# Will this change to a Trainium2 kernel pass its check?

The kernel runs 3 model parts in a row (loftr, citri, dsdec) on the 8 cores of one Trainium2 chip. It is written with Tile and Bass and kept as a source tree under src/, which a build step joins into one file. The check builds it, runs it in the instruction-level simulator with the race detector on, and compares the outputs with a reference. The source before the change passes.

## The change

~~~diff
--- a/src/citri/plan.py
+++ b/src/citri/plan.py
@@ -1,12 +1,12 @@
 WUP, WDOWN, WSQ, WEX = 4, 6, 7, 8
 DENSE = (
-    "ones10 vc2 diag wup wdown wsq wex vr3 vc3 csb cs turn ub mu2 c2 c2q rs3 gb2 hid2 wq3 wkv wuk lat0 lat1 lat2 lat3 lat4 lat5 lat5 rot qs "
+    "ones10 vc2 diag wup wdown wsq wex vr3 vc3 csb cs turn ub mu2 c2 c2q rs3 gb2 hid2 wq3 wkv wuk lat0 lat1 lat2 lat3 lat4 lat5 rot qs "
     "qpad whose "
 )
 PAIR = (
-    "ident gb2 h3p hidp psend wup wdown wgate wupg wuk wukT lat0 lat1 latT "
+    "ident gb2 h3p hidp psend wup wdown wgate wupg wuk wukT lat0 lat1 lat2 latT "
 )
 DOWN = (
-    "ident y0o vc2 hid2 precv wdown yT ysum ysb wsq lat2 lat3 lat4 lat5 latT "
+    "ones5 ident y0o vc2 hid2 precv wdown yT ysum ysb wsq lat3 lat4 lat5 latT "
 )
 
--- a/src/common/arena.py
+++ b/src/common/arena.py
@@ -12,7 +12,7 @@
     return out, base
 CONST = [
     ("ident", [128, 128], BF), ("ones5", [128, 128], BF), ("ones10", [128, 128], BF), ("ones11", [128, 128], BF),
-    ("e0", [128, 182], BF), ("edge", [128, 4], F32), ("eps", [128, 2], F32), ("brow", [128, 4, 512], BF),
+    ("e0", [128, 182], BF), ("edge", [128, 4], F32), ("eps", [128, 4], F32), ("brow", [128, 4, 512], BF),
     ("vr1", [8, 128], BF), ("vr1b", [20, 128], BF), ("vc1", [128, 28], F32), ("vr2", [88, 128], BF), ("vr2b", [57, 128], BF), ("vc2", [128, 145], F32),
     ("vr3", [32, 128], BF), ("vc3", [128, 32], F32), ("turn", [64, 64], BF), ("gc", [6, 512], BF), ("whose", [96, 2, 6], BF), ("cs", [64, 2], F32), ("csb", [64, 2], BF),
 ]
--- a/src/common/consts.py
+++ b/src/common/consts.py
@@ -1,19 +1,20 @@
+import math
 import concourse.bass as bass
 import numpy as np
 from src.common.ops import AF, OP
-from src.loftr.config import ROWS
+from src.loftr.config import EPS, EPS_MIX, ROWS, SMALL
 from src.common import transposes
 def fixed(k, n):
     nc, a = k.nc, k.a
     for t, v in ((a.ones5[:], 1 / 512), (a.brow[:], 0.0), (a.e0[:], 0.0)):
         nc.vector.memset(t, v).then_inc(k.dve, 1)
     nc.vector.wait_ge(k.dve, n.dve + 3)
-    for t, v in ((a.e0[0:1, :], 1.0), (a.eps[:, 0:1], 1e-5), (a.eps[:, 1:2], 1e-6)):
+    for t, v in ((a.e0[0:1, :], 1.0), *((a.eps[:, i:i + 1], v) for i, v in enumerate((EPS, EPS_MIX, EPS_MIX * SMALL, math.log(SMALL))))):
         nc.vector.memset(t, v).then_inc(k.dve, 1)
     nc.gpsimd.memset(a.ident[:], 0.0).then_inc(k.pool, 1)
     nc.gpsimd.wait_ge(k.pool, n.pool + 1)
     nc.gpsimd.affine_select(out=a.ident[:], in_=a.ident[:], compare_op=OP.not_equal, fill=1.0, base=0, pattern=[[-1, 128]], channel_multiplier=1).then_inc(k.pool, 1)
-    return n._replace(dve=n.dve + 6, pool=n.pool + 2)
+    return n._replace(dve=n.dve + 8, pool=n.pool + 2)
 def means(k, n):
     for t, v in ((k.a.ones10[:], 1 / 1024), (k.a.ones11[:], 1 / 2048)):
         k.nc.vector.memset(t, v).then_inc(k.dve, 1)
--- a/src/loftr/config.py
+++ b/src/loftr/config.py
@@ -1,5 +1,5 @@
 D, HEADS, HD, HID = 512, 8, 64, 1024
-EPS, EPS_MIX = 1e-5, 1e-6
+EPS, EPS_MIX, SMALL = 1e-5, 1e-6, 2.0 ** -20
 ROWS = ((0, 128, 6, 6), (128, 22, 5, 5), (150, 32, 0, 0))
 NP = 182
 TILES = ((0, 128), (128, 54))
--- a/src/loftr/query.py
+++ b/src/loftr/query.py
@@ -1,6 +1,6 @@
 from src.common import stream
 from src.common.ops import AF, OP
-from src.loftr.config import NP
+from src.loftr.config import NP, SMALL
 from src.loftr.plan import WQ
 from src.common.gemm import block, product
 def project(k, n):
@@ -34,9 +34,9 @@
             ins.then_inc(k.pe, 1)
         den = a.neg[:, h, 0:2 * NP]
         nc.scalar.wait_ge(k.pe, n.pe + 2 * h + 1)
-        nc.scalar.activation(out=den, in_=a.f32(3 + h)[:, 0:2 * NP], func=AF.Ln, bias=a.eps[:, 1:2]).then_inc(k.act, 1)
+        nc.scalar.activation(out=den, in_=a.f32(3 + h)[:, 0:2 * NP], func=AF.Ln, scale=SMALL, bias=a.eps[:, 2:3]).then_inc(k.act, 1)
         nc.scalar.wait_ge(k.act, n.act + 2 * h + 1)
-        nc.scalar.activation(out=den, in_=den, func=AF.Exp, scale=-1.0).then_inc(k.act, 1)
+        nc.scalar.activation(out=den, in_=den, func=AF.Exp, scale=-1.0, bias=a.eps[:, 3:4]).then_inc(k.act, 1)
         nc.vector.wait_ge(k.pe, n.pe + 2 * h + 2)
         nc.vector.wait_ge(k.act, n.act + 2 * h + 2)
         nc.vector.tensor_tensor(a.mixT[:, 2 * h:2 * h + 2, :].rearrange("p b c -> p (b c)"), a.f32(1 + h)[:, 0:2 * NP], den, OP.mult).then_inc(k.dve, 1)
--- a/src/schedule.py
+++ b/src/schedule.py
@@ -82,7 +82,7 @@
     with section(k, "pair", "01234567", plan2.PAIR):
         n = vectors.pads(k, n)
         n = cache.keys(k, n, 4)
-        n = cache.latents(k, n, 0, ((5, 6, 0), (7, 4, 0)))
+        n = cache.latents(k, n, 0, ((5, 6, 0), (7, 4, 0), (5, 6, 2)))
         n = up.run(k, n, False)
         n = down.partial(k, n)
         close(k, n, "pair")
@@ -95,7 +95,8 @@
     with section(k, "down", "01234567", plan2.DOWN, ("gate", 3, a.e2s[:])):
         n = down.own(k, n)
         n = gate.squeeze(k, n, k.mark.gate)
-        n = cache.latents(k, n, 2, ((3, 4, 0), (5, 6, 0), (1, 2, 0), (7, 4, 2)))
+        n = cache.latents(k, n, 3, ((3, 4, 0), (5, 6, 0), (1, 2, 0)))
+        consts.warm(k, 7, 16)
         close(k, n, "down")
     return n
 def third(k, n):
~~~

## Review

The change moves latents lat2 from section down to section pair, adds a warm call, and widens eps to four columns. How does schedule.py order the sections and their contents?

~~~text
$ cat -n src/schedule.py | sed -n '1,80p'
1	from src.citri import conv, down, gate, pair, up
2	from src.citri import load as load2
3	from src.citri import norm as norm2
4	from src.citri import out as out2
5	from src.citri import plan as plan2
6	from src.common import consts, rows, stream
7	from src.common.kernel import START
8	from src.common.sections import close, section, solo
9	from src.dsdec import cache, context, final, latent, scores, vectors, weights
10	from src.dsdec import down as down3
11	from src.dsdec import load as load3
12	from src.dsdec import mlp as mlp3
13	from src.dsdec import oproj as oproj3
14	from src.dsdec import plan as plan3
15	from src.dsdec import query as query3
16	from src.loftr import kv, load, mlp, norm, oproj, out, query, state
17	from src.loftr import plan as plan1
18	def first(k):
19	    with section(k, "state", "01234567", plan1.STATE, ("state", 4, k.a.ssend[:])):
20	        load.start(k)
21	        n = consts.fixed(k, START)
22	        k.nc.tensor.wait_ge(k.dve, 1)
23	        consts.warm(k, 3, 60)
24	        n = h = norm.first(k, n)
25	        n = p = kv.project(k, n, 0, h)
26	        n = h = norm.second(k, n)
27	        n = kv.counts(k, n)
28	        n = kv.activate(k, n, 0, p.pe)
29	        n = p = kv.project(k, n, 1, h)
30	        n = kv.activate(k, n, 1, p.pe)
31	        n = kv.state(k, n, k.mark.state)
32	        n = query.project(k, n)
33	        n = load2.taps(k, n)
34	        n = load2.columns(k, n)
35	        n = load.columns(k, n)
36	        n = consts.means(k, n)
37	        n = state.blank(k, n)
38	        consts.warm(k, 3, 24)
39	        close(k, n, "state")
40	    return n
41	def second(k, n):
42	    a = k.a
43	    with section(k, "dense", "01234567", plan1.DENSE + plan2.DENSE,
44	                 ("h3", 1, a.h3[:]), ("y0r", 1, a.y0r[:])):
45	        stream.behind(k, 1)
46	        n = vectors.columns(k, n)
47	        n = mlp.bias(k, n)
48	        n = norm2.bias(k, n)
49	        n = conv.diagonals(k, n, range(8))
50	        n = state.total(k, n)
51	        n = query.mix(k, n)
52	        n = o = oproj.run(k, n)
53	        n = mlp.norm(k, n)
54	        n = mlp.up(k, n)
55	        n = vectors.turn(k, n)
56	        n = mlp.down(k, n)
57	        stream.run(k, plan1.WMUP, load.weights(k, "w_mup", "w_mdown"))
58	        stream.run(k, plan2.WUP, load2.second(k, o.pe))
59	        n = conv.edges(k, n)
60	        load3.latent(k)
61	        n = c = conv.run(k, n)
62	        n = r = out.turn(k, n)
63	        n = vectors.blank(k, n)
64	        n = norm2.run(k, n, c.pe)
65	        k.nc.vector.wait_ge(k.dve, n.dve)
66	        k.nc.vector.nop().then_inc(k.mark.h3, 1)
67	        n = up.run(k, n, True)
68	        n = out.copy(k, n, r.pe)
69	        k.nc.vector.wait_ge(k.dve, n.dve)
70	        k.nc.vector.nop().then_inc(k.mark.y0r, 1)
71	        stream.run(k, plan3.WQ, load3.second(k))
72	        close(k, n, "dense")
73	    k.tc.no_sync_barrier()
74	    return n
75	def half(k, n):
76	    a = k.a
77	    pair.norm(k)
78	    with solo(k, "rows0", k.y0[:, :], a.y0r[:]):
79	        rows.send(k, out.places(k, k.y0), k.far.y0, k.sent.y0)
80	        k.nc.gpsimd.nop().then_inc(k.mark.rows0, 1)
~~~

The printed lines end at line 80, before sections pair and down. What stands before and after the two latents calls, and what follows section down?

~~~text
$ cat -n src/schedule.py | sed -n '80,150p'
80	        k.nc.gpsimd.nop().then_inc(k.mark.rows0, 1)
81	    k.tc.no_sync_barrier()
82	    with section(k, "pair", "01234567", plan2.PAIR):
83	        n = vectors.pads(k, n)
84	        n = cache.keys(k, n, 4)
85	        n = cache.latents(k, n, 0, ((5, 6, 0), (7, 4, 0)))
86	        n = up.run(k, n, False)
87	        n = down.partial(k, n)
88	        close(k, n, "pair")
89	    k.tc.no_sync_barrier()
90	    pair.parts(k, n)
91	    with solo(k, "y0", k.y0[:, :], k.a.y0r[:]):
92	        rows.keep(k, out.places(k, k.y0), k.own.y0)
93	        rows.landed(k, k.y0, k.far.y0, 3, (k.own.y0, 48), k.mark.y0)
94	    rows.store(k, k.y0, k.outs[0])
95	    with section(k, "down", "01234567", plan2.DOWN, ("gate", 3, a.e2s[:])):
96	        n = down.own(k, n)
97	        n = gate.squeeze(k, n, k.mark.gate)
98	        n = cache.latents(k, n, 2, ((3, 4, 0), (5, 6, 0), (1, 2, 0), (7, 4, 2)))
99	        close(k, n, "down")
100	    return n
101	def third(k, n):
102	    a = k.a
103	    with section(k, "gate", "01234567", plan3.GATE, ("kvs", 1, a.kvs[:]), ("qs", 2, a.qs[:])):
104	        stream.behind(k, 2)
105	        stream.run(k, plan3.WGATE, load3.third(k))
106	        n = gate.excite(k, n)
107	        n = o = out2.own(k, n)
108	        consts.warm(k, 0, 22)
109	        n = gate.forward(k, n)
110	        n = query3.norm(k, n)
111	        n = q = query3.project(k, n, k.mark.kvs)
112	        n = query3.absorb(k, n, k.mark.qs)
113	        for sem, value in ((k.act, q.act), (k.dve, q.dve), (k.mark.qs, 2)):
114	            k.nc.tensor.wait_ge(sem, value)
115	        n = d = out2.rest(k, n)
116	        n = cache.rotary(k, n, (7, 3, 4))
117	        n = out2.turn(k, n, o.pool, d.dve)
118	        close(k, n, "gate")
119	    return n
120	def fourth(k, n):
121	    with section(k, "attend", "01234567", plan3.ATTEND, ("mixs", 1, k.a.mixs[:])):
122	        stream.behind(k, 3)
123	        stream.run(k, plan3.WUV, load3.fourth(k))
124	        n = p = scores.pack(k, n)
125	        n = final.blank(k, n)
126	        k.nc.tensor.wait_ge(k.act, p.act)
127	        k.nc.tensor.wait_ge(k.dve, p.dve)
128	        n = a = scores.scores(k, n, 0, 1)
129	        n = b = scores.scores(k, n, 1, 1)
130	        n = latent.run(k, n)
131	        k.nc.tensor.wait_ge(k.dve, n.dve)
132	        n = c = scores.scores(k, n, 0, 0)
133	        n = d = scores.scores(k, n, 1, 0)
134	        shifted = []
135	        for t, counts in enumerate(((a.pe, c.pe), (b.pe, d.pe))):
136	            n = weights.shift(k, n, t, counts)
137	            shifted.append(n.dve)
138	        scaled = []
139	        for t in range(2):
140	            n = w = weights.powers(k, n, t, shifted[t])
141	            n = weights.divide(k, n, t, w.act)
142	            n = weights.new(k, n, t)
143	            scaled.append(n.dve)
144	        for t in range(2):
145	            n = weights.turn(k, n, t, scaled[t])
146	        n = context.context(k, n)
147	        n = context.mix(k, n, k.mark.mixs)
148	        consts.warm(k, 3, 24)
149	        close(k, n, "attend")
150	    return n
~~~

latents comes from cache of src.dsdec (schedule.py line 9); section down holds own, squeeze and latents in that order. How does latents use its first argument, its bank triples and its waits?

~~~text
$ cat -n src/dsdec/cache.py | sed -n '1,60p'
1	from src.common import stream
2	from src.dsdec.plan import LAT, ROT, WUK
3	from src.common import transposes
4	def keys(k, n, bank):
5	    nc, a = k.nc, k.a
6	    stream.wait(nc.tensor, k, WUK)
7	    transposes.turn(k, bank, ((a.wuk[:, c, h, :], h * 512 + c * 128) for h in range(2) for c in range(4))).then_inc(k.pe, 1)
8	    nc.vector.wait_ge(k.pe, n.pe + 1)
9	    nc.vector.tensor_copy(a.wukT[:].rearrange("p h c -> p (h c)"), a.bf(bank)).then_inc(k.dve, 1)
10	    return n._replace(pe=n.pe + 1, dve=n.dve + 1)
11	def latents(k, n, first, banks):
12	    nc, a = k.nc, k.a
13	    for i, (*pair, left) in enumerate(banks):
14	        b = first + i
15	        for h in range(2):
16	            bank = a.bf(pair[h])
17	            nc.tensor.wait_ge(*((k.dve, n.dve + left) if h else (k.act, n.act + left)))
18	            if h == 0:
19	                stream.wait(nc.tensor, k, LAT + b)
20	            cols = [slice(128 * (2 * h + c), 128 * (2 * h + c) + 128) for c in range(2)]
21	            transposes.turn(k, pair[h], ((a.lat[b][:, j, cols[c]], c * 512 + j * 128) for c in range(2) for j in range(4))).then_inc(k.pe, 1)
22	            engine, copy, sem = ((nc.scalar, nc.scalar.copy, k.act), (nc.vector, nc.vector.tensor_copy, k.dve))[h]
23	            engine.wait_ge(k.pe, n.pe + 2 * i + h + 1)
24	            src = bank.rearrange("p (c s) -> p c s", c=2)
25	            for s, at in ((0, 0), (1, 257)):
26	                copy(a.latT[:, b, 2 * h:2 * h + 2, at:at + 256], src[:, :, s * 256:s * 256 + 256]).then_inc(sem, 1)
27	    m = len(banks)
28	    return n._replace(pe=n.pe + 2 * m, act=n.act + 2 * m, dve=n.dve + 2 * m)
29	def rotary(k, n, banks):
30	    nc, a = k.nc, k.a
31	    stream.wait(nc.tensor, k, ROT)
32	    for i in range(3):
33	        bank = a.bf(banks[i])
34	        transposes.turn(k, banks[i], ((a.rot[:, 2 * i + b, j, :], b * 512 + j * 128) for b in range(2) for j in range(4))).then_inc(k.pe, 1)
35	        engine, copy, sem = ((nc.scalar, nc.scalar.copy, k.act) if i == 1 else (nc.vector, nc.vector.tensor_copy, k.dve))
36	        engine.wait_ge(k.pe, n.pe + i + 1)
37	        src = bank[0:64, :].rearrange("p (b s) -> p b s", b=2)
38	        for s, at in ((0, 0), (1, 257)):
39	            copy(a.rotT[:, 2 * i:2 * i + 2, at:at + 256], src[:, :, s * 256:s * 256 + 256]).then_inc(sem, 1)
40	    return n._replace(pe=n.pe + 3, act=n.act + 2, dve=n.dve + 4)
~~~

Lines 13 to 28 of cache.py show that a bank's reuse waits on act and dve counts and each lat tile waits on stream slot LAT+b. How does stream.py number, queue and wait for the loads?

~~~text
$ cat -n src/common/stream.py | sed -n '1,50p'
1	from src.common.kernel import RING
2	def run(k, first, loads):
3	    sp = k.nc.sync
4	    for i, (out, src, credits) in enumerate(loads, first):
5	        if i >= RING:
6	            sp.wait_ge(k.ring[i % RING], 16 * (i // RING))
7	        for sem, value in credits:
8	            sp.wait_ge(sem, value)
9	        sp.dma_start(out=out, in_=src).then_inc(k.ring[i % RING], 16)
10	def landed(k, i):
11	    return k.ring[i % RING], 16 * (i // RING + 1)
12	def wait(engine, k, i):
13	    engine.wait_ge(*landed(k, i))
14	def release(k):
15	    k.tc.no_sync_barrier()
16	    k.nc.gpsimd.nop().then_inc(k.go, 1)
17	    k.tc.no_sync_barrier()
18	def behind(k, i):
19	    k.nc.sync.wait_ge(k.go, i)
~~~

stream.py lines 4 to 9 show loads issued in order on nc.sync, with credits waited before each and a ring of RING semaphores. Which lines of src/ set RING, LAT and WUK, and call release and behind?

~~~text
$ grep -rnE 'RING|\bLAT\b|WUK|ROT\b|WSQ|release\(|behind\(|stream\.(run|wait|landed)' src
src/citri/down.py:10:    stream.wait(nc.tensor, k, WDOWN)
src/citri/gate.py:2:from src.citri.plan import WEX, WSQ
src/citri/gate.py:14:    stream.wait(nc.tensor, k, WSQ)
src/citri/gate.py:28:    stream.wait(nc.tensor, k, WEX)
src/citri/plan.py:1:WUP, WDOWN, WSQ, WEX = 4, 6, 7, 8
src/citri/up.py:16:        ready = [[(k.dve, n.dve - 7 + i), stream.landed(k, WUP + i // 4)] if own and o == 0 else [] for i in range(8)]
src/schedule.py:45:        stream.behind(k, 1)
src/schedule.py:57:        stream.run(k, plan1.WMUP, load.weights(k, "w_mup", "w_mdown"))
src/schedule.py:58:        stream.run(k, plan2.WUP, load2.second(k, o.pe))
src/schedule.py:71:        stream.run(k, plan3.WQ, load3.second(k))
src/schedule.py:104:        stream.behind(k, 2)
src/schedule.py:105:        stream.run(k, plan3.WGATE, load3.third(k))
src/schedule.py:122:        stream.behind(k, 3)
src/schedule.py:123:        stream.run(k, plan3.WUV, load3.fourth(k))
src/schedule.py:154:    stream.release(k)
src/schedule.py:158:    stream.release(k)
src/schedule.py:161:    stream.release(k)
src/schedule.py:173:    stream.release(k)
src/schedule.py:175:        stream.behind(k, 4)
src/schedule.py:176:        stream.run(k, plan3.WDOWN, load3.sixth(k))
src/common/stream.py:1:from src.common.kernel import RING
src/common/stream.py:5:        if i >= RING:
src/common/stream.py:6:            sp.wait_ge(k.ring[i % RING], 16 * (i // RING))
src/common/stream.py:9:        sp.dma_start(out=out, in_=src).then_inc(k.ring[i % RING], 16)
src/common/stream.py:11:    return k.ring[i % RING], 16 * (i // RING + 1)
src/common/stream.py:14:def release(k):
src/common/stream.py:18:def behind(k, i):
src/common/kernel.py:7:RING = 8
src/common/kernel.py:19:        self.ring = [tc.alloc_semaphore(f"ring{i}") for i in range(RING)]
src/loftr/query.py:8:    stream.wait(nc.tensor, k, WQ)
src/loftr/mlp.py:30:    stream.wait(nc.tensor, k, WMUP)
src/loftr/mlp.py:44:    stream.wait(nc.tensor, k, WMDOWN)
src/loftr/load.py:31:    stream.run(k, WQ, weights(k, "w_q", "w_o"))
src/loftr/oproj.py:14:    stream.wait(nc.tensor, k, WO)
src/dsdec/down.py:7:        stream.wait(nc.tensor, k, WDOWN + o)
src/dsdec/query.py:26:    stream.wait(nc.tensor, k, WQ)
src/dsdec/config.py:1:TOK, OWN, HEADS, C, ROT = 48, 6, 16, 512, 64
src/dsdec/mlp.py:28:        stream.wait(nc.tensor, k, load)
src/dsdec/plan.py:1:WQ, WUK, LAT, ROT, WGATE, WUV, WO, WUP, WDOWN = 9, 10, 11, 17, 18, 19, 23, 24, 25
src/dsdec/cache.py:2:from src.dsdec.plan import LAT, ROT, WUK
(45 lines in all)
~~~

The grep gave RING 8, LAT 11 and load3.second on the stream from WQ, so lat2 is slot 13, but not its credits. In dsdec/load.py, what do latent and second load, with what credits?

~~~text
$ cat -n src/dsdec/load.py | sed -n '1,70p'
1	def cache(k, b):
2	    return k.a.lat[b][:], k.ins["dsdec_lat_past"][b].rearrange("(p j) c -> p j c", p=128), ()
3	def columns_of(k, tile, name):
4	    return tile[:, :, 0:352], k.ins["dsdec_w_" + name].rearrange("(b p) c -> p b c", p=128), ()
5	def values(k, b):
6	    return k.a.wuv[b][:], k.ins["dsdec_w_uv"].rearrange("(b p) h e -> p b (h e)", p=128)[:, b], ()
7	def second(k):
8	    a, ins = k.a, k.ins
9	    return [(a.wq3[:], ins["dsdec_w_q"].rearrange("(b p) c -> p b c", p=128), ()), (a.wuk[:], ins["dsdec_w_uk"].rearrange("(b p) h e -> p b h e", p=128), ()),
10	            *(cache(k, b) for b in range(6)), (a.rot[:], ins["dsdec_rot_past"].rearrange("b (p j) c -> p b j c", p=128), ())]
11	def latent(k):
12	    k.nc.scalar.dma_start(out=k.a.wkv[:], in_=k.ins["dsdec_w_kv"].rearrange("(b p) c -> p b c", p=128)).then_inc(k.small.latent, 16)
13	def third(k):
14	    return [columns_of(k, k.a.wgate, "gate")]
15	def fourth(k):
16	    return [*(values(k, b) for b in range(4)), (k.a.wo3[:], k.ins["dsdec_w_o"].rearrange("(b p) c -> p b c", p=128), ()), columns_of(k, k.a.wupg, "up")]
17	def sixth(k):
18	    w = k.ins["dsdec_w_down"].rearrange("(r i) c -> i r c", r=8)
19	    t = k.a.wdown3[:].rearrange("p (r o) c -> p r o c", o=3)
20	    return [*((t[:, :, o, :], w[128 * o:128 * o + 128], ()) for o in range(2)), (t[0:96, :, 2, :], w[256:352], ())]
~~~

The loads of second carry empty credits, so lat2 comes in order as slot 13. The change also widens eps: how does arena.py place each tile?

~~~text
$ cat -n src/common/arena.py | sed -n '1,80p'
1	from src.common.ops import BF, F32
2	BASE, END = 16640, 229344
3	BANKS = 8
4	def lay(base, *items):
5	    out = {}
6	    for name, shape, dtype in items:
7	        size = 4 if dtype == F32 else 2
8	        for n in shape[1:]:
9	            size *= n
10	        out[name] = (base, shape, dtype)
11	        base += -(-size // 32) * 32
12	    return out, base
13	CONST = [
14	    ("ident", [128, 128], BF), ("ones5", [128, 128], BF), ("ones10", [128, 128], BF), ("ones11", [128, 128], BF),
15	    ("e0", [128, 182], BF), ("edge", [128, 4], F32), ("eps", [128, 2], F32), ("brow", [128, 4, 512], BF),
16	    ("vr1", [8, 128], BF), ("vr1b", [20, 128], BF), ("vc1", [128, 28], F32), ("vr2", [88, 128], BF), ("vr2b", [57, 128], BF), ("vc2", [128, 145], F32),
17	    ("vr3", [32, 128], BF), ("vc3", [128, 32], F32), ("turn", [64, 64], BF), ("gc", [6, 512], BF), ("whose", [96, 2, 6], BF), ("cs", [64, 2], F32), ("csb", [64, 2], BF),
18	]
19	ACT1 = [
20	    ("x", [128, 2, 512], BF), ("xh", [128, 2, 512], BF), ("st1", [128, 2, 6], F32), ("mv1", [128, 2, 2], F32), ("rs1", [128, 2], F32),
21	    ("hT", [128, 4, 182], BF), ("neg", [128, 2, 512], F32), ("ek", [128, 2, 512], BF), ("kk", [128, 2, 512], BF), ("vv", [128, 2, 4, 129], BF),
22	    ("ssend", [128, 4, 65], BF), ("sall", [128, 8, 260], BF), ("sn", [128, 4, 128], BF), ("sd", [128, 4, 128], BF),
23	    ("qT", [128, 4, 182], BF), ("mixT", [128, 4, 182], BF), ("x1b", [128, 4, 182], BF), ("c1", [128, 4, 182], BF), ("c1q", [128, 4, 182], BF),
24	    ("mu1", [128, 182], F32), ("rs2", [128, 182], F32), ("h2", [128, 4, 183], BF), ("gb1", [128, 8], F32), ("hid1", [128, 8, 182], BF),
25	]
26	KEEP = [("y0c", [128, 4, 182], BF), ("y0o", [128, 4, 160], BF), ("y0r", [128, 2, 512], BF)]
27	ACT2 = [
28	    ("ub", [128, 8, 128], BF), ("c2", [128, 8, 128], BF), ("c2q", [128, 8, 128], BF), ("mu2", [128, 128], F32), ("rs3", [128, 128], F32), ("h3", [128, 8, 129], BF), ("gb2", [128, 8], F32), ("h3p", [128, 8, 129], BF),
29	    ("hid2", [128, 8, 128], BF), ("hidp", [128, 8, 128], BF), ("precv", [128, 8, 128], BF), ("yT", [128, 8, 128], BF), ("ysum", [128, 8], F32), ("ysb", [128, 8], BF),
30	    ("e2s", [128, 73], BF), ("e2r", [128, 8, 73], BF), ("sq", [128, 4], F32), ("sqb", [128, 1], BF), ("gl", [128, 3, 8], F32),
31	    ("y1T", [128, 8, 128], BF), ("y1r", [128, 1024], BF),
32	]
33	ACT3 = [
34	    ("x3f", [128, 8, 48], F32), ("x3", [128, 8, 48], BF), ("x3q", [128, 8, 48], BF), ("xg", [128, 16, 48], BF), ("r3", [128, 48], F32), ("r3c", [48, 1], F32),
35	    ("qn", [128, 2, 48], BF), ("qr", [64, 2, 48], BF), ("qs", [128, 8, 10, 6], BF), ("qall", [128, 8, 10, 6], BF), ("qpad", [128, 5, 6, 32], BF),
36	    ("kvs", [48, 72], BF), ("kvall", [6, 8, 72], BF), ("latn", [6, 576], BF), ("lsq", [6, 4], F32), ("krt", [64, 6], BF),
37	    ("P", [96, 2, 513], BF), ("smx", [96, 2, 8], F32), ("PT", [128, 2, 4, 96], BF), ("pn", [96, 2, 6], BF), ("PTn", [6, 2, 96], BF), ("ctxT", [128, 4, 96], BF),
38	    ("y2T", [128, 16, 48], BF), *((f"y2r{q}", [48, 512], BF) for q in range(4)), ("rotT", [64, 6, 513], BF),
39	]
40	PSEND = [("psend", [128, 8, 128], BF)]
41	ACT3B = [
42	    ("mixs", [128, 16, 6], BF), ("mixall", [128, 8, 96], BF), ("os", [128, 2, 48], BF), ("oall", [128, 8, 96], BF),
43	    ("xn", [128, 16, 48], F32), ("xnq", [128, 16, 48], BF), ("xg2", [128, 16, 48], BF), ("r4", [128, 48], F32),
44	    ("gt", [128, 3, 48], F32), ("tt", [128, 3, 48], F32), ("ut", [128, 3, 48], F32), ("hid3", [128, 3, 48], BF), ("fs", [128, 96], BF),
45	]
46	W1 = [("wk", [128, 4, 512], BF), ("wv", [128, 4, 512], BF), ("wq", [128, 4, 512], BF), ("wo", [128, 4, 512], BF)]
47	W1B = [("wdown", [128, 8, 1024], BF)]
48	W1C = [("wo3", [128, 16, 256], BF), ("hidall", [128, 8, 144], BF), ("fall", [128, 8, 96], BF)]
49	W2 = [("wmup", [128, 4, 1024], BF), ("wmdown", [128, 8, 512], BF)]
50	W2B = [("wgate", [128, 16, 384], BF)]
51	W3 = [("wup", [128, 8, 1024], BF)]
52	W3B = [(f"wuv{b}", [128, 2048], BF) for b in range(4)]
53	W4 = [("wupg", [128, 16, 384], BF)]
54	DIAG = [("diag", [128, 8, 11, 128], BF)]
55	DIAGB = [("latT", [128, 6, 4, 513], BF)]
56	OWN = [("wq3", [128, 16, 384], BF), ("wsq", [128, 8, 128], BF), ("wex", [128, 1024], BF), *((f"lat{b}", [128, 4, 512], BF) for b in range(6)), ("rot", [128, 6, 4, 64], BF),
57	       ("wkv", [128, 16, 72], BF), ("wuk", [128, 4, 2, 128], BF), ("wukT", [128, 2, 512], BF)]
58	LATE = [("wdown3", [128, 24, 256], BF)]
59	def plan():
60	    spots, marks = {}, {}
61	    def put(mark, base, items, room=None):
62	        got, end = lay(base, *items)
63	        assert room is None or end <= base + room, (mark, end - base, room)
64	        spots.update(got)
65	        marks[mark] = end
66	        return end
67	    a = put("const", BASE, CONST)
68	    b = max(put("act1", a, ACT1), put("act3", a, ACT3))
69	    put("psend", a, PSEND)
70	    c = put("keep", b, KEEP)
71	    d = put("act2", c, ACT2)
72	    put("act3b", c, ACT3B, 12832)
73	    e = put("w1", d, W1)
74	    put("w1b", d, W1B, e - d)
75	    put("w1c", d, W1C, e - d)
76	    f = put("w2", e, W2)
77	    put("w2b", e, W2B, f - e)
78	    h = put("w3", f, W3)
79	    put("w3b", f, W3B, h - f)
80	    f = put("w4", h, W4)
~~~

Line 11 rounds each tile up to 32 bytes, so eps at 2 columns (8 bytes) and 4 columns (16 bytes) fills the same slot. How do consts.py fixed and warm count, and what orders warm's writes?

~~~text
$ cat -n src/common/consts.py | sed -n '1,30p'
1	import concourse.bass as bass
2	import numpy as np
3	from src.common.ops import AF, OP
4	from src.loftr.config import ROWS
5	from src.common import transposes
6	def fixed(k, n):
7	    nc, a = k.nc, k.a
8	    for t, v in ((a.ones5[:], 1 / 512), (a.brow[:], 0.0), (a.e0[:], 0.0)):
9	        nc.vector.memset(t, v).then_inc(k.dve, 1)
10	    nc.vector.wait_ge(k.dve, n.dve + 3)
11	    for t, v in ((a.e0[0:1, :], 1.0), (a.eps[:, 0:1], 1e-5), (a.eps[:, 1:2], 1e-6)):
12	        nc.vector.memset(t, v).then_inc(k.dve, 1)
13	    nc.gpsimd.memset(a.ident[:], 0.0).then_inc(k.pool, 1)
14	    nc.gpsimd.wait_ge(k.pool, n.pool + 1)
15	    nc.gpsimd.affine_select(out=a.ident[:], in_=a.ident[:], compare_op=OP.not_equal, fill=1.0, base=0, pattern=[[-1, 128]], channel_multiplier=1).then_inc(k.pool, 1)
16	    return n._replace(dve=n.dve + 6, pool=n.pool + 2)
17	def means(k, n):
18	    for t, v in ((k.a.ones10[:], 1 / 1024), (k.a.ones11[:], 1 / 2048)):
19	        k.nc.vector.memset(t, v).then_inc(k.dve, 1)
20	    return n._replace(dve=n.dve + 2)
21	def warm(k, bank, count):
22	    for i in range(count):
23	        k.nc.tensor.matmul(k.a.f32(bank)[:, 0:128], k.a.ones5[:], k.a.ones5[:], start=True, stop=True)
24	def edges(k, engine, pid):
25	    table = np.ones((8, 128, 4), np.float32)
26	    own = np.zeros(256, np.float32)
27	    for first, count, before, after in ROWS:
28	        own[first + before:first + count - after] = 1
29	    table[:, :, 0], table[:, :, 1] = own[:128], own[128:]
30	    table[0, :, 2] = 0
~~~

With the change, fixed raises its own dve count by 8, matching three plus five memsets, and warm issues plain matmuls into a bank without any wait. Which counts does squeeze wait on in section down, before warm?

~~~text
$ cat -n src/citri/gate.py | sed -n '1,60p'
1	from src.citri.config import NEXT, VEC
2	from src.citri.plan import WEX, WSQ
3	from src.common import exchange, stream
4	from src.common.ops import AF, AX, OP, spread
5	from src.common.gemm import product
6	def squeeze(k, n, mark):
7	    nc, a = k.nc, k.a
8	    nc.gpsimd.wait_ge(k.pool, n.pool)
9	    nc.gpsimd.tensor_copy(a.e2s[:, 48:72].rearrange("p (b c) -> p b c", b=4), a.y0o[:, :, NEXT]).then_inc(mark, 1)
10	    nc.gpsimd.wait_ge(k.dve, n.dve)
11	    nc.gpsimd.tensor_copy(a.e2s[:, 0:48].rearrange("p (b c) -> p b c", b=8), a.yT[:, :, NEXT]).then_inc(mark, 1)
12	    nc.vector.wait_ge(k.dve, n.dve)
13	    nc.vector.tensor_copy(a.ysb[:], a.ysum[:]).then_inc(k.dve, 1)
14	    stream.wait(nc.tensor, k, WSQ)
15	    nc.tensor.wait_ge(k.dve, n.dve + 1)
16	    out = a.f32(0)[:, 0:1]
17	    product(k, out, ((a.wsq[:, i, :], a.ysb[:, i:i + 1]) for i in range(8))).then_inc(k.pe, 1)
18	    nc.vector.wait_ge(k.pe, n.pe + 1)
19	    nc.vector.tensor_copy(a.e2s[:, 72:73], out).then_inc(mark, 1)
20	    return n._replace(pe=n.pe + 1, dve=n.dve + 1)
21	def gather(k):
22	    exchange.broadcast(k.tc, (k.a.e2r[:], k.a.e2s[:], exchange.GATHER))
23	def excite(k, n):
24	    nc, a = k.nc, k.a
25	    nc.vector.tensor_reduce(a.sq[:, 0:1], a.e2r[:, :, 72], AX.X, OP.add).then_inc(k.dve, 1)
26	    nc.scalar.wait_ge(k.dve, n.dve + 1)
27	    nc.scalar.activation(out=a.sqb[:], in_=a.sq[:, 0:1], func=AF.Relu, scale=1 / 1024, bias=a.vc2[:, VEC["b_sq"]:VEC["b_sq"] + 1]).then_inc(k.act, 1)
28	    stream.wait(nc.tensor, k, WEX)
29	    nc.tensor.wait_ge(k.act, n.act + 1)
30	    for o in range(8):
31	        ins = nc.tensor.matmul(a.f32(1)[:, o:o + 1], a.wex[:, o * 128:o * 128 + 128], a.sqb[:], start=True, stop=True)
32	    ins.then_inc(k.pe, 1)
33	    nc.vector.wait_ge(k.pe, n.pe + 1)
34	    nc.vector.tensor_tensor(a.gl[:, 1, :], a.f32(1)[:, 0:8], a.vc2[:, VEC["b_ex"]:VEC["b_ex"] + 8], OP.add).then_inc(k.dve, 1)
35	    nc.scalar.wait_ge(k.dve, n.dve + 2)
36	    nc.scalar.activation(out=a.gl[:, 1, :], in_=a.gl[:, 1, :], func=AF.Tanh, scale=0.5).then_inc(k.act, 1)
37	    nc.scalar.preload_act_table_set("natural_log_exp_and_others")
38	    nc.vector.wait_ge(k.act, n.act + 2)
39	    nc.vector.scalar_tensor_tensor(a.gl[:, 2, :], a.gl[:, 1, :], 1.0, a.gl[:, 0, :], OP.add, OP.mult).then_inc(k.dve, 1)
40	    return n._replace(pe=n.pe + 1, act=n.act + 2, dve=n.dve + 3)
41	def forward(k, n):
42	    nc, a = k.nc, k.a
43	    y = a.e2r[:, :, 0:48].rearrange("p r (b c) -> p b r c", b=8)
44	    x = a.e2r[:, :, 48:72].rearrange("p r (b c) -> p b r c", b=4)
45	    t = a.x3f[:].rearrange("p b (r c) -> p b r c", r=8)
46	    out = a.x3[:].rearrange("p b (r c) -> p b r c", r=8)
47	    nc.vector.wait_ge(k.dve, n.dve)
48	    nc.vector.tensor_tensor(t, y, spread(spread(a.gl[:, 2, :], 2, 8), 3, 6), OP.mult).then_inc(k.dve, 1)
49	    nc.vector.wait_ge(k.dve, n.dve + 1)
50	    for h in range(2):
51	        nc.vector.tensor_tensor(out[:, 4 * h:4 * h + 4], t[:, 4 * h:4 * h + 4], x, OP.add).then_inc(k.dve, 1)
52	    return n._replace(dve=n.dve + 3)
~~~

Which banks do partial and own of citri/down.py fill, and which engines read them with which counts?

~~~text
$ cat -n src/citri/down.py | sed -n '1,50p'
1	from src.citri.config import VEC
2	from src.citri.pair import HALF
3	from src.citri.plan import WDOWN
4	from src.common import stream
5	from src.common.gemm import block, product
6	from src.common.ops import OP
7	def partial(k, n):
8	    nc, a = k.nc, k.a
9	    nc.tensor.wait_ge(k.dve, n.dve)
10	    stream.wait(nc.tensor, k, WDOWN)
11	    for o in range(8):
12	        out = a.f32(4 + o % 4)[:, 0:128]
13	        if o >= 4:
14	            nc.tensor.wait_ge(k.act, n.act + o - 3)
15	        product(k, out, ((block(a.wdown, i, o), a.hidp[:, i, :], *[(k.act, n.act - 7 + i)] * (o == 0)) for i in range(8))).then_inc(k.pe, 1)
16	        nc.scalar.wait_ge(k.pe, n.pe + o + 1)
17	        nc.scalar.copy(a.psend[:, o, :], out).then_inc(k.act, 1)
18	    return n._replace(pe=n.pe + 8, act=n.act + 8)
19	def own(k, n):
20	    nc, a = k.nc, k.a
21	    for o in range(8):
22	        out = a.f32(o)[:, 0:128]
23	        product(k, out, ((block(a.wdown, i, o), a.hid2[:, i, :]) for i in range(8))).then_inc(k.pe, 1)
24	    nc.vector.wait_ge(k.pair.parts, HALF)
25	    for o in range(8):
26	        nc.vector.wait_ge(k.pe, n.pe + o + 1)
27	        bias = a.vc2[:, VEC["b_down"] + o:VEC["b_down"] + o + 1]
28	        nc.vector.scalar_tensor_tensor(a.yT[:, o, :], a.f32(o)[:, 0:128], bias, a.precv[:, o, :], OP.add, OP.add, accum_out=a.ysum[:, o:o + 1]).then_inc(k.dve, 1)
29	    return n._replace(pe=n.pe + 8, dve=n.dve + 8)
~~~

gate.py lines 12 to 15 and down.py line 28 show that bank 7 is read by nc.vector before the tensor engine passes squeeze, so warm comes after that reader. In citri/up.py, which banks does run fill right after the longer latents call?

~~~text
$ cat -n src/citri/up.py | sed -n '1,50p'
1	from src.citri.config import VEC
2	from src.citri.pair import HALF
3	from src.citri.plan import WUP
4	from src.common import stream
5	from src.common.gemm import block, product
6	from src.common.ops import AF, OP
7	def run(k, n, own):
8	    nc, a = k.nc, k.a
9	    x, hid, width = (a.h3, a.hid2, 129) if own else (a.h3p, a.hidp, 128)
10	    if not own:
11	        nc.tensor.wait_ge(k.pair.h3, HALF)
12	    for o in range(8):
13	        out = a.f32(o % 4)
14	        if o >= 4 or not own:
15	            nc.tensor.wait_ge(k.act, n.act + o - 3)
16	        ready = [[(k.dve, n.dve - 7 + i), stream.landed(k, WUP + i // 4)] if own and o == 0 else [] for i in range(8)]
17	        product(k, out[:, 0:width], ((block(a.wup, i, o), x[:, i, 0:width], *ready[i]) for i in range(8))).then_inc(k.pe, 1)
18	        if own:
19	            at = VEC["b_up"] + o
20	            nc.vector.wait_ge(k.pe, n.pe + o + 1)
21	            nc.vector.tensor_tensor(a.gb2[:, o:o + 1], out[:, 128:129], a.vc2[:, at:at + 1], OP.add).then_inc(k.dve, 1)
22	            nc.scalar.wait_ge(k.dve, n.dve + o + 1)
23	        nc.scalar.wait_ge(k.pe, n.pe + o + 1)
24	        nc.scalar.activation(out=hid[:, o, :], in_=out[:, 0:128], func=AF.Gelu_apprx_tanh, bias=a.gb2[:, o:o + 1]).then_inc(k.act, 1)
25	    return n._replace(pe=n.pe + 8, act=n.act + 8, dve=n.dve + (8 if own else 0))
~~~

up.py lines 13 to 15 show banks 0 to 3 and waits on act counts at n.act - 3 upward, so the third latents pair in banks 5 and 6 does not meet them. In loftr/query.py, how does mix use Ln and Exp?

~~~text
$ cat -n src/loftr/query.py | sed -n '1,50p'
1	from src.common import stream
2	from src.common.ops import AF, OP
3	from src.loftr.config import NP
4	from src.loftr.plan import WQ
5	from src.common.gemm import block, product
6	def project(k, n):
7	    nc, a = k.nc, k.a
8	    stream.wait(nc.tensor, k, WQ)
9	    nc.tensor.wait_ge(k.small.loftr, 96)
10	    for h in range(2):
11	        for b in (2 * h, 2 * h + 1):
12	            out = a.f32(4 + h)[:, (b % 2) * NP:(b % 2) * NP + NP]
13	            ins = product(k, out, [(block(a.brow, 2, b), a.e0[:])] + [(block(a.wq, i, b), a.hT[:, i, :]) for i in range(4)])
14	        ins.then_inc(k.pe, 1)
15	    for h in range(2):
16	        nc.vector.wait_ge(k.pe, n.pe + h + 1)
17	        nc.vector.tensor_scalar(a.neg[:, h, 0:2 * NP], a.f32(4 + h)[:, 0:2 * NP], 0.0, None, OP.min).then_inc(k.dve, 1)
18	    for h in range(2):
19	        ek = a.ek[:, h, 0:2 * NP]
20	        nc.scalar.wait_ge(k.dve, n.dve + h + 1)
21	        nc.scalar.activation(out=ek, in_=a.neg[:, h, 0:2 * NP], func=AF.Exp).then_inc(k.act, 1)
22	        nc.vector.wait_ge(k.act, n.act + h + 1)
23	        nc.vector.scalar_tensor_tensor(a.qT[:, 2 * h:2 * h + 2, :].rearrange("p b c -> p (b c)"), a.f32(4 + h)[:, 0:2 * NP], 0.0, ek, OP.max, OP.add).then_inc(k.dve, 1)
24	    return n._replace(pe=n.pe + 2, act=n.act + 2, dve=n.dve + 4)
25	def mix(k, n):
26	    nc, a = k.nc, k.a
27	    for h in range(2):
28	        for i, (w, bank) in enumerate(((a.sd, 3), (a.sn, 1))):
29	            if h == 0:
30	                nc.tensor.wait_ge(k.act, n.act - 1 + i)
31	                nc.tensor.wait_ge(k.dve, n.dve - 1 + i)
32	            for g in (2 * h, 2 * h + 1):
33	                ins = nc.tensor.matmul(a.f32(bank + h)[:, (g % 2) * NP:(g % 2) * NP + NP], w[:, g, :], a.qT[:, g, :], start=True, stop=True)
34	            ins.then_inc(k.pe, 1)
35	        den = a.neg[:, h, 0:2 * NP]
36	        nc.scalar.wait_ge(k.pe, n.pe + 2 * h + 1)
37	        nc.scalar.activation(out=den, in_=a.f32(3 + h)[:, 0:2 * NP], func=AF.Ln, bias=a.eps[:, 1:2]).then_inc(k.act, 1)
38	        nc.scalar.wait_ge(k.act, n.act + 2 * h + 1)
39	        nc.scalar.activation(out=den, in_=den, func=AF.Exp, scale=-1.0).then_inc(k.act, 1)
40	        nc.vector.wait_ge(k.pe, n.pe + 2 * h + 2)
41	        nc.vector.wait_ge(k.act, n.act + 2 * h + 2)
42	        nc.vector.tensor_tensor(a.mixT[:, 2 * h:2 * h + 2, :].rearrange("p b c -> p (b c)"), a.f32(1 + h)[:, 0:2 * NP], den, OP.mult).then_inc(k.dve, 1)
43	    return n._replace(pe=n.pe + 4, act=n.act + 4, dve=n.dve + 2)
~~~

With the change, query.py lines 37 and 39 give Exp(-Ln(S(d+eps)) + ln S), that is 1/(d+eps), unchanged in value; its own counts do not change. Three points were not settled by lines read: the Ln bounds, the bank use of vectors.pads, and the build step's handling of import math. What does the check say of the whole change?

## Verdict

1. The change moves lat2's transposes from down to pair, adds a warm burst on bank 7, widens eps and rescales query.mix.
2. Banks in pair: cache.py line 17 makes the third pair (5, 6, 2) wait for act and dve counts n+2, the two copies of each bank's first use. Bank 4 is reused after keys, whose dve copy lies inside n.dve. up.py uses banks 0 to 3; down.py line 9 waits for all dve copies before bank 4, and line 15 waits for later act counts.
3. Loads: lat2 is slot 13 (LAT 11 + 2), with empty credits, issued in dense; cache.py line 19 waits for its landing. No pair data stands ahead of it in those lines, so no cycle was seen.
4. Down covers lat3 to lat5 with first 3, so latT stays complete. Bank 7: down.py line 28 reads it on nc.vector; gate.py line 15 holds the tensor engine behind that read, so warm is safe. ones5 is listed.
5. eps occupies one 32-byte slot at either width. fixed makes 3 + 5 = 8 dve increments and returns 8.
6. Exp(-(ln S + ln(d+eps)) + ln S) is 1/(d+eps). The risk that weighs most is the Ln range, still open, likely harmless. The bank use of vectors.pads and import math also stay open, likely harmless. Result: passes.

Forecast: passes.

## The check

~~~text
tile_stack_loftr_citri_dsdec.py: 49 modules, 1560 lines
Relative error of output 0 in the simulator: 2.717e-03
Relative error of output 1 in the simulator: 3.251e-03
Relative error of output 2 in the simulator: 4.533e-03
1 passed
~~~

## What the pass rests on

The check printed 1 passed, with relative errors of 2.717e-03, 3.251e-03 and 4.533e-03 for the three outputs; a pass alone does not show what guards lat2. The third triple (5, 6, 2) in section pair reuses banks 5 and 6. Does the check report an unordered overwrite of those banks when its left count becomes 0?

The left count 2 of the third triple makes cache.py line 17 hold the tensor engine at act n.act + 2 before bank 5 and dve n.dve + 2 before bank 6, which are the two copies of lat0 out of each bank. With 0, both waits are met at entry, and the waits of the second triple are also at n.act and n.dve. The transposes of lat2 then overwrite banks 5 and 6 with no order against the scalar and vector copies of lat0. The kernel should fail with a race on bank 5 or bank 6.

~~~diff
--- a/src/schedule.py
+++ b/src/schedule.py
@@ -82,7 +82,7 @@
     with section(k, "pair", "01234567", plan2.PAIR):
         n = vectors.pads(k, n)
         n = cache.keys(k, n, 4)
-        n = cache.latents(k, n, 0, ((5, 6, 0), (7, 4, 0), (5, 6, 2)))
+        n = cache.latents(k, n, 0, ((5, 6, 0), (7, 4, 0), (5, 6, 0)))
         n = up.run(k, n, False)
         n = down.partial(k, n)
         close(k, n, "pair")
~~~

Data race: the race detector likely reports RaceCondition in section pair between a tensor engine transpose into bank 5 or bank 6 and the scalar or vector copy of lat0 from that bank.

~~~text
tile_stack_loftr_citri_dsdec.py: 49 modules, 1560 lines
E   concourse.bass_interp.WorkerRaceCondition: Worker process crashed during simulation: 1 (exit code 1), 2 (exit code 1), 3 (exit code 1), 4 (exit code 1), 5 (exit code 1), 6 (exit code 1), 7 (exit code 1), 8 (exit code 1)
E   Worker 1 raised bass_rust.PsumBankConflict: PSUM bank conflict (core 0): PE WRITE(bank5) and the earlier Activation READ(bank5) both use PSUM bank 5, partitions 0-31, and nothing orders them: the earlier instruction is Activation instruction #73 and engine PE is only synchronized with Activation instructions through #71. Two engines may not access one 2048-byte PSUM bank within the same 32-partition quadrant at the same time, reads included and whether or not their bytes overlap (here partitions 0-127 on Activation and 0-127 on PE): the bank is one single-ported RAM per partition and the hardware does not arbitrate. On trn2 the NEFF runs to completion and NRT reports TRAINIUM_NC_ERROR_TYPE_PSUM_COLLISION (NRT_EXEC_COMPLETED_WITH_ERR, code 1004), a colliding read can return corrupted data and a colliding Activation or DVE write is mostly dropped; measured for every pairing of a PE write, an Activation read or write and a DVE read or write in one block, clean across quadrants and across banks. Order the two with a semaphore wait, or put them on different banks. (neuron-cc's schedul
E   Prior Instruction I-2443 : ACT TensorCopy out=[dt.bfloat16@timed_kernel/latT_223_set+257:[[12312, 128], [513, 2], [1, 256]]] in=[dt.bfloat16@bank5_set+256:[[1024, 128], [512, 2], [1, 256]]]  update:S[at_act]++1 layer=timed_kernel
E   Current Instruction I-2483 :  PE Matmult wait:S[ring5]>=32 out=[dt.bfloat16@bank5_set:[[1024, 128], [1, 128]]] in=[dt.bfloat16@timed_kernel/ident_94_set:[[128, 128], [1, 128]], dt.bfloat16@timed_kernel/lat2_229_set:[[2048, 128], [1, 128]]] start_tensor_calc=True stop_tensor_calc=True is_transpose=True tile_size=(128, 128) tile_position=(0, 0)  layer=timed_kernel
E   Prior READ AP: PhysicalAccessPattern(ap=[[1024, 128], [512, 2], [1, 256]], offset=256, dtype=dt.bfloat16, dynamic_ap_info=None, memref='bank5', memsetref='bank5_set', shape_register=None, bass_ap=None)
E   Current WRITE AP: PhysicalAccessPattern(ap=[[1024, 128], [1, 128]], offset=0, dtype=dt.bfloat16, dynamic_ap_info=None, memref='bank5', memsetref='bank5_set', shape_register=None, bass_ap=None)
E   Prior Instruction Traceback:
E     File "test_sim_stack_loftr_citri_dsdec.py", line 1161, in test_tile_stack_loftr_citri_dsdec
E       _rtest()
E     File "test_sim_stack_loftr_citri_dsdec.py", line 867, in test_tile_stack_loftr_citri_dsdec
E       _ret = tile_stack_loftr_citri_dsdec_kernel(tc, ins, outs)
E     File "src/main.py:9, in tile_stack_loftr_citri_dsdec_kernel
E       schedule__run(common_kernel__Kernel(tc, ins, outs))
E     File "src/schedule.py:157, in schedule__run
E       n = schedule__half(k, n)
E     File "src/schedule.py:85, in schedule__half
E       n = dsdec_cache__latents(k, n, 0, ((5, 6, 0), (7, 4, 0), (5, 6, 0)))
E     File "src/dsdec/cache.py:26, in dsdec_cache__latents
E       copy(a.latT[:, b, 2 * h:2 * h + 2, at:at + 256], src[:, :, s * 256:s * 256 + 256]).then_inc(sem, 1)
E   Current Instruction Traceback:
E     File "test_sim_stack_loftr_citri_dsdec.py", line 1161, in test_tile_stack_loftr_citri_dsdec
E       _rtest()
E     File "test_sim_stack_loftr_citri_dsdec.py", line 867, in test_tile_stack_loftr_citri_dsdec
E       _ret = tile_stack_loftr_citri_dsdec_kernel(tc, ins, outs)
E     File "src/main.py:9, in tile_stack_loftr_citri_dsdec_kernel
E       schedule__run(common_kernel__Kernel(tc, ins, outs))
E     File "src/schedule.py:157, in schedule__run
E       n = schedule__half(k, n)
E     File "src/schedule.py:85, in schedule__half
E       n = dsdec_cache__latents(k, n, 0, ((5, 6, 0), (7, 4, 0), (5, 6, 0)))
E     File "src/dsdec/cache.py:21, in dsdec_cache__latents
E       common_transposes__turn(k, pair[h], ((a.lat[b][:, j, cols[c]], c * 512 + j * 128) for c in range(2) for j in range(4))).then_inc(k.pe, 1)
E     File "src/common/transposes.py:4, in common_transposes__turn
E       ins = k.nc.tensor.transpose(k.a.bf(bank)[0:m, at:at + n], src, k.a.ident[0:n, 0:n])
E   (The other workers' errors are in this exception's `raised`, and on stderr.)
1 failed
~~~

## Why

In section pair, cache.latents in src/dsdec/cache.py transposes lat2 through banks 5 and 6, which lat0 used first in the same call. The left count 2 in (5, 6, 2) makes line 17 hold the tensor engine until k.act reaches n.act + 2 before bank 5 and k.dve reaches n.dve + 2 before bank 6, after lat0's copies. With left 2 the changed kernel passed; with left 0, worker 1 raised PsumBankConflict: PE's write to bank 5 was unordered with lat0's Activation copy into latT. Both counts were lowered together, so bank 6 is not isolated; neither are eps, the Ln and Exp rescaling, or warm.

In these versions, a triple returning to a bank used earlier in its own latents call held with left 2; with left 0 on banks 5 and 6, the run failed at bank 5.

Read before the verdict: src/schedule.py:1-80, src/schedule.py:80-150, src/dsdec/cache.py:1-60, src/common/stream.py:1-50, src/dsdec/load.py:1-70, src/common/arena.py:1-80, src/common/consts.py:1-30, src/citri/gate.py:1-60, src/citri/down.py:1-50, src/citri/up.py:1-50, src/loftr/query.py:1-50.
